# Will this change to a Trainium2 kernel pass its check?

The kernel runs 3 model parts in a row (siglip, confl, internlm) on the 8 cores of one Trainium2 chip. It is written with Tile and Bass and kept as a source tree under src/, which a build step joins into one file. The check builds it, runs it in the instruction-level simulator with the race detector on, and compares the outputs with a reference. The source before the change passes.

## The change

~~~diff
--- a/src/common/outputs.py
+++ b/src/common/outputs.py
@@ -4,10 +4,9 @@
         out = full[256 * h : 256 * h + 256, w * g : w * g + w].rearrange("(u r i) w -> r u i w", u=2, r=8)
         part = src[32 * g : 32 * g + 32, :].rearrange_multi_partition("(u i) w -> u i w", u=2)
         nc.gpsimd.remote_dma_broadcast_einops(out, part, remote_sem=sem, local_sem=s.sent, repeat="R u i w -> S R u i w")
-def send_blocks(nc, s, full, src, sem):
-    out = full.rearrange("(r i) (q w) -> r i q w", r=8, q=8)
+def send_blocks(nc, s, every, src, sem):
     part = src.rearrange_multi_partition("(q i) w -> q i w", q=8)
-    nc.gpsimd.remote_dma_broadcast_einops(out, part, remote_sem=sem, local_sem=s.sent, repeat="R q i w -> S R i q w")
+    nc.gpsimd.remote_dma_broadcast_einops(every, part, remote_sem=sem, local_sem=s.sent, repeat="R q i w -> S (R i) q w")
 def store(eng, out, full):
     view = lambda t: t.rearrange("(p r) c -> p (r c)", p=128)
     eng.dma_start(out=view(out), in_=view(full))
--- a/src/common/plan.py
+++ b/src/common/plan.py
@@ -23,6 +23,7 @@
                 ("recv0", [128, 2, 1152], BF), ("recv1", [128, 2, 1152], BF), ("hid0", [128, 5, 256], BF), ("hid1", [128, 5, 256], BF))
     yield chain(22528, 50176, ("h1", [128, 9, 512], BF), ("xnat", [128, 4, 1152], BF), ("xn1_0", [128, 1152], BF), ("xn1_1", [128, 1152], BF),
                 ("st1", [128, 4, 3, 6], F), ("mv1", [128, 4, 2], F), ("nx1", [128, 2, 2], F), ("nw1", [128, 2, 2, 2], F), ("x64", [64, 1152], BF))
+    yield chain(50176, 55296, ("y2all", [128, 8, 256], BF))
     yield chain(55296, 67776, ("qT", [128, 2, 512], BF), ("kT", [128, 2, 512], BF), ("V", [128, 4, 144], BF), ("P", [128, 3, 512], BF),
                 ("PT", [128, 2, 512], BF), ("mixT", [128, 2, 512], BF), ("sm", [128, 4, 4], F))
     yield chain(67776, 86272, ("cs", [128, 2, 4, 32], BF), ("cexp", [128, 8, 128], BF), ("cosT", [128, 512], BF), ("sinT", [128, 512], BF), ("swap", [128, 128], BF),
@@ -42,6 +43,6 @@
     yield chain(128480, 144864, ("iw_qkv", [128, 16, 512], BF))
     yield chain(175584, SLAB, ("kTc", [128, 128, 128], BF), ("ics", [128, 2, 64], BF))
     yield chain(55296, 67776, ("rowS", [1, 5632], BF))
-    yield chain(191968, 208352, ("rowT", [1, 1920], BF))
+    yield chain(191968, 208352, ("rowT", [1, 1920], BF), ("sg_qkv", [128, 3, 9, 144], BF))
     yield chain(86272, 94464, ("normS", [128, 2, 288], BF), ("normL", [128, 8, 256], BF))
 
--- a/src/schedule.py
+++ b/src/schedule.py
@@ -16,8 +16,8 @@
 ACT = mybir.ActivationFunctionType
 BF = mybir.dt.bfloat16
 TAIL = "junk hI it1 it2 rot vN snew qb qI sT im isum iP iPb idiag iPT hall1 ident ident32 ics iw_qkv kTc xown recv0 sel selg brow st mv tot nw tmp0 normO gsum y1_0 y1_1"
-LAST = "vN idiag iPT v0 v1 v2 v3 mixI iw_o part0 recv0 perm y1_1 sel y2"
-LATER = "y2 mixI y1_0 hI it1 it2 rot vN snew qb qI sT im isum iP iPb idiag iPT".split()
+LAST = "vN idiag iPT v0 v1 v2 v3 mixI iw_o part0 recv0 perm y1_1 sel y2 y2all"
+LATER = "y2 y2all mixI y1_0 hI it1 it2 rot vN snew qb qI sT im isum iP iPb idiag iPT".split()
 def prologue(nc, a, s, stream, ins, vs, vc, vt):
     splan.vectors(vs, ins)
     vectors.load(nc.scalar, vs, a["rowS"], s.vec_in)
@@ -163,7 +163,7 @@
         a.place(table)
     s, stream = Sems(tc), Stream(tc)
     vs, vc, vt = vectors.Vectors(), vectors.Columns(), vectors.Vectors()
-    full = [nc.dram_tensor(f"full{i}", list(o.shape), BF) for i, o in enumerate(outs)]
+    full = [nc.dram_tensor(f"full{i}", list(o.shape), BF) for i, o in enumerate(outs[0:2])]
     with tc.tile_critical(name="blocks", done={(s.fin, 1): a.listed(None, range(8), LATER) + [full[0][:, :]]}):
         prologue(nc, a, s, stream, ins, vs, vc, vt)
         later_loads(nc, a, s, stream, ins)
@@ -178,13 +178,13 @@
             nc.sync.wait_ge(sem, n)
         nc.sync.nop().then_inc(s.fin1, 1)
     outputs.store(nc.sync, outs[1], full[1])
-    with tc.tile_critical(name="last", done={(s.fin2, 1): a.listed(LAST, (0, 1, 2, 3, 5, 6)) + [full[2][:, :]]}):
+    with tc.tile_critical(name="last", done={(s.fin2, 1): a.listed(LAST, (0, 1, 2, 3, 5, 6))}):
         mix.values(nc, a, s, stream)
         mix.project(nc, a, s, stream)
         mix.collect(nc, a, s, 7)
-        outputs.send_blocks(nc, s, full[2], a["y2"][:, :], s.last)
+        outputs.send_blocks(nc, s, a["y2all"][:, :, :], a["y2"][:, :], s.last)
         nc.gpsimd.wait_ge(s.sent, 16 * (1 + 24 + 12 + 16 + 1 + 1))
         nc.gpsimd.wait_ge(s.last, 16)
         nc.gpsimd.nop().then_inc(s.fin2, 1)
-    outputs.store(nc.sync, outs[2], full[2])
+    nc.sync.dma_start(out=outs[2][:, :], in_=a["y2all"][:, :, :].rearrange("p q w -> p (q w)"))
 
--- a/src/siglip/layer.py
+++ b/src/siglip/layer.py
@@ -4,23 +4,23 @@
 from src.siglip.config import D, DH, EPS, FF, K, W
 ACT = mybir.ActivationFunctionType
 def start(nc, a, s, stream, rows, finish):
-    qkv.fold(nc, a, s, stream)
     for pair in range(2):
         for j in range(2):
             entry.statistics(nc, a, 2 * pair + j, stream.at(plan.X0 + 2 * pair + j))
         entry.normalize(nc, a, s, pair)
         if pair == 0:
-            qkv.scale(nc, a, s, 0)
+            qkv.scale(nc, a, s, stream, 0)
         for j in range(2):
             entry.turn(nc, a, s, 2 * pair + j)
             entry.keep(nc, a, s, 2 * pair + j)
         if pair == 0:
-            qkv.scale_k(nc, a, s)
+            qkv.scale_k(nc, a, s, stream)
             finish()
-            qkv.biases(nc, a, s, rows)
         else:
-            qkv.scale(nc, a, s, 2)
+            qkv.scale(nc, a, s, stream, 2)
         qkv.keys(nc, a, s, pair)
+    qkv.fold(nc, a, s, stream)
+    qkv.biases(nc, a, s, rows)
     qkv.keep(nc, a, s)
     qkv.values(nc, a, s)
     entry.residual(nc, a, s)
--- a/src/siglip/qkv.py
+++ b/src/siglip/qkv.py
@@ -5,7 +5,7 @@
 ACT = mybir.ActivationFunctionType
 BANKS = (4, 7, 5, 6)
 def fold(nc, a, s, stream):
-    t, w, ps, bias = nc.tensor, a["sw_qkv"], a.f32(4, 6), a["biasA"]
+    t, w, ps, bias = nc.tensor, a["sw_qkv"], a.f32(0, 6), a["biasA"]
     t.wait_ge(s.col_act, 1)
     for i in range(3):
         t.wait_ge(*stream.at(plan.WQ + i))
@@ -13,27 +13,25 @@
             out = ps[0:DH, 2 * i + hd : 2 * i + hd + 1]
             for c in range(K):
                 x = t.matmul(out, w[:, i, c, hd * DH : hd * DH + DH], bias[:, c : c + 1], start=c == 0, stop=c == K - 1, skip_group_check=True)
-        x.then_inc(s.fold_pe, 1)
-def scale(nc, a, s, i):
-    w = a["sw_qkv"][:, i, :, :]
+    x.then_inc(s.fold_pe, 1)
+def scale(nc, a, s, stream, i):
     nc.vector.wait_ge(s.col_act, 1)
-    nc.vector.wait_ge(s.fold_pe, i + 1)
-    nc.vector.tensor_tensor(w, w, a["gainA"][:, :].unsqueeze(2).broadcast_to([128, K, QKV]), ALU.mult).then_inc(s.fold_w, 1)
-def scale_k(nc, a, s):
-    nc.scalar.wait_ge(s.fold_pe, 2)
+    nc.vector.wait_ge(*stream.at(plan.WQ + i))
+    gain = a["gainA"][:, :].unsqueeze(2).broadcast_to([128, K, QKV])
+    nc.vector.tensor_tensor(a["sg_qkv"][:, i, :, :], a["sw_qkv"][:, i, :, :], gain, ALU.mult).then_inc(s.fold_w, 1)
+def scale_k(nc, a, s, stream):
+    nc.scalar.wait_ge(s.col_act, 1)
+    nc.scalar.wait_ge(*stream.at(plan.WK))
     for c in range(K):
-        w = a["sw_qkv"][:, 1, c, :]
-        x = nc.scalar.activation(w, w, ACT.Copy, scale=a["gainA"][:, c : c + 1])
+        x = nc.scalar.activation(a["sg_qkv"][:, 1, c, :], a["sw_qkv"][:, 1, c, :], ACT.Copy, scale=a["gainA"][:, c : c + 1])
     x.then_inc(s.fold_k, 1)
 def biases(nc, a, s, rows):
-    nc.vector.wait_ge(s.fold_pe, 3)
-    nc.vector.tensor_tensor(a["qkvb"][0:DH, :], a.f32(4, 6)[0:DH, :], rows[0:DH, 0:6], ALU.add).then_inc(s.fold_dve, 1)
+    nc.vector.wait_ge(s.fold_pe, 1)
+    nc.vector.tensor_tensor(a["qkvb"][0:DH, :], a.f32(0, 6)[0:DH, :], rows[0:DH, 0:6], ALU.add).then_inc(s.fold_dve, 1)
 def keys(nc, a, s, h):
-    t, h1, w = nc.tensor, a["h1"], a["sw_qkv"]
+    t, h1, w = nc.tensor, a["h1"], a["sg_qkv"]
     t.wait_ge(s.n1_act, 2 * h + 2)
     t.wait_ge(s.n1_evd, 2 * h + 2)
-    if not h:
-        t.wait_ge(s.fold_dve, 1)
     for g in range(4):
         i, hd = g // 2, g % 2
         t.wait_ge(*((s.fold_w, 1), (s.fold_k, 1))[i])
@@ -46,14 +44,16 @@
         i, hd = g // 2, g % 2
         ps, b = a.f32(BANKS[g])[0:DH, :], a["qkvb"][0:DH, g : g + 1]
         if i:
+            nc.scalar.wait_ge(s.fold_dve, 1)
             nc.scalar.wait_ge(s.qk_pe, 5 + g)
             nc.scalar.activation(a["kT"][0:DH, hd, :], ps, ACT.Identity, bias=b).then_inc(s.qk_act, 1)
         else:
             nc.vector.wait_ge(s.qk_pe, 5 + g)
             nc.vector.tensor_scalar(a["qT"][0:DH, hd, :], ps, b, SCALE, ALU.add, ALU.mult).then_inc(s.qk_dve, 1)
 def values(nc, a, s):
-    t, h1, w = nc.tensor, a["h1"], a["sw_qkv"]
+    t, h1, w = nc.tensor, a["h1"], a["sg_qkv"]
     t.wait_ge(s.fold_w, 2)
+    t.wait_ge(s.fold_dve, 1)
     for u in range(4):
         ps = a.f32(u, QKV)
         for c in range(K):
~~~

## Review

The diff moves the bias fold after the keys, adds a scaled weight tile sg_qkv beside rowT, and adds y2all at 50176. Which tiles are placed in which byte ranges of src/common/plan.py before the change?

~~~text
$ cat -n src/common/plan.py | sed -n '1,60p'
1	from concourse import mybir
2	BF, F = mybir.dt.bfloat16, mybir.dt.float32
3	SLAB = 208896
4	def chain(o, end, *items):
5	    out = {}
6	    for name, shape, dtype in items:
7	        n = 4 if dtype == F else 2
8	        for s in shape[1:]:
9	            n *= s
10	        out[name] = (o, shape, dtype)
11	        o += -(-n // 32) * 32
12	    assert o <= end, (items[0][0], o, end)
13	    return out
14	def tables():
15	    yield chain(0, 2176, ("ident", [128, 128], BF), ("sel", [128, 2, 32], BF), ("gsum", [128, 128], F), ("selg", [4, 128], BF), ("perm", [128, 128], BF),
16	                ("fold", [128, 32], F), ("ident32", [128, 128], F), ("junk", [128, 8], F))
17	    yield chain(2176, 11072, ("biasA", [128, 9], BF), ("gainA", [128, 9], F), ("colC", [128, 96], BF), ("vecS", [128, 64], F), ("vecC", [128, 96], F), ("taps", [128, 15], F),
18	                ("brow", [4, 8, 288], BF), ("qkvb", [128, 6], F))
19	    yield chain(11072, 22528, ("xown", [128, 2, 288], F), ("xn0", [128, 288], BF), ("xn1", [128, 288], BF), ("tmp0", [128, 288], F), ("tmp1", [128, 288], F),
20	                ("normO", [128, 2, 256], BF), ("hsend0", [128, 288], BF), ("hsend1", [128, 288], BF), ("st", [128, 2, 6], F),
21	                ("mv", [128, 2, 2], F), ("tot", [128, 2, 4], F), ("nw", [128, 2, 2, 4], F), ("y0_0", [128, 288], BF), ("y0_1", [128, 288], BF), ("y1_0", [128, 256], BF), ("y1_1", [128, 256], BF), ("y2", [128, 256], BF))
22	    yield chain(22528, 55296, ("hall0", [128, 8, 288], BF), ("hall1", [128, 8, 288], BF), ("part0", [128, 2, 1152], BF), ("part1", [128, 2, 1152], BF),
23	                ("recv0", [128, 2, 1152], BF), ("recv1", [128, 2, 1152], BF), ("hid0", [128, 5, 256], BF), ("hid1", [128, 5, 256], BF))
24	    yield chain(22528, 50176, ("h1", [128, 9, 512], BF), ("xnat", [128, 4, 1152], BF), ("xn1_0", [128, 1152], BF), ("xn1_1", [128, 1152], BF),
25	                ("st1", [128, 4, 3, 6], F), ("mv1", [128, 4, 2], F), ("nx1", [128, 2, 2], F), ("nw1", [128, 2, 2, 2], F), ("x64", [64, 1152], BF))
26	    yield chain(55296, 67776, ("qT", [128, 2, 512], BF), ("kT", [128, 2, 512], BF), ("V", [128, 4, 144], BF), ("P", [128, 3, 512], BF),
27	                ("PT", [128, 2, 512], BF), ("mixT", [128, 2, 512], BF), ("sm", [128, 4, 4], F))
28	    yield chain(67776, 86272, ("cs", [128, 2, 4, 32], BF), ("cexp", [128, 8, 128], BF), ("cosT", [128, 512], BF), ("sinT", [128, 512], BF), ("swap", [128, 128], BF),
29	                ("diag", [128, 15, 128], BF), ("uT", [128, 526], BF), ("qraw", [128, 512], BF), ("kraw", [128, 512], BF), ("vraw", [128, 2, 256], BF), ("rt", [128, 2, 256], F),
30	                ("sig", [128, 2, 256], F), ("cst", [128, 4, 6], F), ("cmv", [128, 4, 2], F), ("csq", [128, 2, 4], F), ("ctot", [128, 2, 4], F), ("cstall", [128, 8, 8], F), ("cn", [128, 4, 128], BF))
31	    yield chain(67776, 86272, ("hI", [128, 8, 128], BF), ("it1", [128, 384], F), ("it2", [128, 384], F), ("rot", [128, 384], F), ("vN", [128, 128], BF),
32	                ("snew", [128, 2], F), ("qb", [128, 256], BF), ("qI", [128, 128, 2], BF), ("sT", [128, 256], F), ("im", [128, 4], F), ("isum", [128, 8], F),
33	                ("iP", [128, 2, 128], F), ("iPb", [128, 2, 128], BF), ("idiag", [128, 2, 128], BF), ("iPT", [128, 128, 2], BF), ("mixI", [128, 256], BF))
34	    yield chain(77536, 86272, ("rowL", [4, 10, 256], BF))
35	    yield chain(94880, 128480, ("sw_qkv", [128, 3, 9, 144], BF), ("sw_o", [72, 2, 1152], BF), ("sw_up", [128, 9, 538], BF), ("sw_down", [128, 5, 1152], BF))
36	    yield chain(94464, 102656, ("v0", [128, 32, 128], BF))
37	    yield chain(144864, 153056, ("v1", [128, 32, 128], BF))
38	    yield chain(102656, 110848, ("iw_o", [128, 2, 2048], BF))
39	    yield chain(112096, 128480, ("v2", [128, 32, 128], BF), ("v3", [128, 32, 128], BF))
40	    yield chain(128480, 175584, ("cw_f1up", [128, 8, 512], BF), ("cw_f1down", [128, 4, 1024], BF), ("cw_qkv", [128, 3, 8, 128], BF), ("cw_o", [128, 1, 1024], BF),
41	                ("cw_pw1", [128, 2, 8, 128], BF), ("cw_pw2", [128, 1, 1024], BF), ("cw_f2up", [128, 8, 512], BF), ("cw_f2down", [128, 4, 1024], BF))
42	    yield chain(128480, 144864, ("iw_qkv", [128, 16, 512], BF))
43	    yield chain(175584, SLAB, ("kTc", [128, 128, 128], BF), ("ics", [128, 2, 64], BF))
44	    yield chain(55296, 67776, ("rowS", [1, 5632], BF))
45	    yield chain(191968, 208352, ("rowT", [1, 1920], BF))
46	    yield chain(86272, 94464, ("normS", [128, 2, 288], BF), ("normL", [128, 8, 256], BF))
~~~

plan.py places y2all at 50176 to 54272, over hid0 (from 50176) and hid1 (from 52736). sg_qkv would start at 191968 + 1920 x 2 = 195808, inside kTc (175584 to 208352). Hazards so far: kTc's load over sg_qkv, and y2all over hid0 and hid1. When does schedule.py start the loads and layers?

~~~text
$ cat -n src/schedule.py | sed -n '1,80p'
1	from concourse import mybir
2	from src.common import consts, outputs, own, plan, vectors
3	from src.common.arena import Arena
4	from src.common.sems import Sems
5	from src.common.stream import Stream
6	from src.common.warm import table, warm
7	from src.confl import attn, chain, conv, ff, tables
8	from src.confl import plan as cplan
9	from src.confl import qkv as cqkv
10	from src.internlm import keys, mix, scores, spread
11	from src.internlm import plan as iplan
12	from src.internlm import qkv as iqkv
13	from src.siglip import entry
14	from src.siglip import layer as siglip
15	from src.siglip import plan as splan
16	ACT = mybir.ActivationFunctionType
17	BF = mybir.dt.bfloat16
18	TAIL = "junk hI it1 it2 rot vN snew qb qI sT im isum iP iPb idiag iPT hall1 ident ident32 ics iw_qkv kTc xown recv0 sel selg brow st mv tot nw tmp0 normO gsum y1_0 y1_1"
19	LAST = "vN idiag iPT v0 v1 v2 v3 mixI iw_o part0 recv0 perm y1_1 sel y2"
20	LATER = "y2 mixI y1_0 hI it1 it2 rot vN snew qb qI sT im isum iP iPb idiag iPT".split()
21	def prologue(nc, a, s, stream, ins, vs, vc, vt):
22	    splan.vectors(vs, ins)
23	    vectors.load(nc.scalar, vs, a["rowS"], s.vec_in)
24	    splan.load(nc, a, stream, ins)
25	    consts.make(nc, a, s)
26	    splan.load_rest(nc, a, stream, ins)
27	    pid = nc.sync.partition_id()
28	    cplan.load(nc, a, stream, ins, pid)
29	    cplan.vectors(vc, vt, ins, pid)
30	    iplan.vectors(vc, ins)
31	    vectors.load(nc.sync, vt, a["rowT"], s.vec_in3)
32	    vectors.load_columns(nc.sync, vc, a["colC"], s.vec_in2)
33	    iplan.keys(nc, a, stream, ins, 0)
34	    nc.tensor.wait_ge(s.con_dve, 1)
35	    ps, loaded = a.f32(7, vs.w), (s.vec_in, 16 * len(vs.loads))
36	    vectors.columns(nc, a, vs, a["rowS"], ps, loaded, s.vec_pe, slice(0, 18))
37	    nc.scalar.wait_ge(s.vec_pe, 1)
38	    nc.scalar.copy(a["biasA"][:, :], ps[:, 0:9])
39	    nc.scalar.copy(a["gainA"][:, :], ps[:, 9:18]).then_inc(s.col_act, 1)
40	    entry.residual_load(nc, a, s, ins, nc.gpsimd.partition_id())
41	    nc.tensor.wait_ge(s.col_act, 1)
42	    vectors.columns(nc, a, vs, a["rowS"], ps, loaded, s.vec_pe, slice(18, None))
43	def later_loads(nc, a, s, stream, ins):
44	    nc.sync.wait_ge(s.gat[1], 48)
45	    nc.sync.wait_ge(s.vec_pe, 3)
46	    iplan.keys(nc, a, stream, ins, 1)
47	    iplan.weights(nc, a, stream, ins)
48	    iplan.last(nc, a, stream, ins)
49	    nc.sync.wait_ge(s.dn_pe, 40)
50	    nc.sync.wait_ge(s.gat[1], 64)
51	    iplan.values(nc, a, stream, ins)
52	def blocks(nc, a, s, stream, vs, vc, vt, full):
53	    S, C = (lambda n: a["vecS"][:, vs.col[n] :]), (lambda n: a["vecC"][:, vc.col[n] :])
54	    C1 = lambda n: C(n)[:, 0:1]
55	    key = lambda c: keys.chunk(nc, a, s, stream, c, (4, 7))
56	    got = lambda h, k, row, factor: chain.collect(nc, a, s, h, k, cplan.ROW[row][1], factor, stream.at(cplan.ROW[row][0]))
57	    take = lambda h: chain.handover(nc, a, s, h, 1, 288, stream.at(splan.BD))
58	    go = lambda h, k, n: chain.settle(nc, a, s, h, k, n)
59	    out = lambda h, k: own.launch(nc, a, s, h, k, 256)
60	    def finish():
61	        vectors.keep(nc, a.f32(7, vs.w), a["vecS"][:, 0 : vs.w], (s.vec_pe, 2), s.vec_dve)
62	        for eng in (nc.scalar, nc.vector, nc.tensor):
63	            eng.wait_ge(s.vec_dve, 1)
64	    siglip.start(nc, a, s, stream, S("b_q"), finish)
65	    siglip.mixes(nc, a, s, stream)
66	    table(nc, a, ACT.Gelu_apprx_tanh, 0)
67	    sgo = lambda h: siglip.settle(nc, a, s, h)
68	    up_bias = a["vecS"][:, vs.col["b_up"] : vs.col["b_up"] + 4], S("b_up_t")
69	    siglip.up(nc, a, s, stream, 0, up_bias, {1: lambda: siglip.collect(nc, a, s, stream, 1), 2: lambda: sgo(1), 4: lambda: own.launch(nc, a, s, 1, 0, 288)})
70	    nc.tensor.wait_ge(s.at_x, 4)
71	    vectors.columns(nc, a, vt, a["rowT"], a.f32(4, 15), (s.vec_in3, 16), s.vec_pe)
72	    vectors.keep(nc, a.f32(4, 15), a["taps"][:, :], (s.vec_pe, 3), s.vec_dve)
73	    vectors.keep(nc, a["colC"][:, 0 : vc.w], a["vecC"][:, 0 : vc.w], (s.vec_in2, 16 * len(vc.loads)), s.vec_dve)
74	    for eng in (nc.scalar, nc.vector):
75	        eng.wait_ge(s.vec_dve, 3)
76	    tables.expand(nc, a, s, stream, a["taps"])
77	    siglip.down(nc, a, s, stream, 0, {})
78	    nc.tensor.wait_ge(s.vec_dve, 3)
79	    tables.norms(nc, a, s, stream)
80	    nc.vector.wait_ge(s.tab_act, 7)
~~~

schedule.py loads keys part 0 in the prologue (line 33) and part 1 on the sync queue after gat[1] 48 and vec_pe 3 (lines 44 to 46). Which bytes of kTc does each part write, and does part 0 reach 195808?

~~~text
$ cat -n src/internlm/plan.py | sed -n '1,70p'
1	KEYS = 42
2	W = KEYS + 8
3	WO, ICOS, ISIN = range(W + 6, W + 9)
4	VALS = W + 9
5	KB, VB = 16, 32
6	def vectors(vec, ins):
7	    for t in range(2):
8	        vec.add(f"ilm_g{t}", ins["internlm_g_a"][1024 * t : 1024 * t + 1024], 8)
9	def keys(nc, a, stream, ins, part):
10	    src = ins["internlm_k_past"].rearrange("b k s e -> s (b k) e")
11	    for c in range(4 * part, 4 * part + 4):
12	        stream.load(nc.sync, KEYS + c, a["kTc"][:, KB * c : KB * c + KB, :], src[:, KB * c : KB * c + KB, :])
13	def values(nc, a, stream, ins):
14	    src = ins["internlm_v_past"].rearrange("b k s e -> s (b k) e")
15	    for c in range(4):
16	        stream.load(nc.sync, VALS + c, a[f"v{c}"][:, :, :], src[:, VB * c : VB * c + VB, :])
17	def weights(nc, a, stream, ins):
18	    lo, i = 0, W
19	    for n in ("w_q", "w_k", "w_v"):
20	        w = ins[f"internlm_{n}"]
21	        for t in range(2):
22	            out = a["iw_qkv"][:, 8 * t : 8 * t + 8, lo : lo + w.shape[1]]
23	            stream.load(nc.sync, i, out, w[1024 * t : 1024 * t + 1024, :].rearrange("(p c) n -> p c n", c=8))
24	            i += 1
25	        lo += w.shape[1]
26	def last(nc, a, stream, ins):
27	    stream.load(nc.sync, WO, a["iw_o"][:, :, :], ins["internlm_w_o"].rearrange("(g p) n -> p g n", p=128))
28	    for i, n in ((ICOS, "cos"), (ISIN, "sin")):
29	        stream.load(nc.sync, i, a["ics"][:, i - ICOS, :], ins[f"internlm_{n}"].broadcast_to([128, 64]))
~~~

schedule.py calls siglip start with the finish hook and later the mixes. This is qkv.py before the change: which PSUM banks, semaphores and tiles do the fold, keys, keep and values use?

~~~text
$ cat -n src/siglip/qkv.py | sed -n '1,80p'
1	from concourse import mybir
2	from src.siglip import plan
3	from src.siglip.config import DH, HEADS, K, QKV, SCALE
4	ALU = mybir.AluOpType
5	ACT = mybir.ActivationFunctionType
6	BANKS = (4, 7, 5, 6)
7	def fold(nc, a, s, stream):
8	    t, w, ps, bias = nc.tensor, a["sw_qkv"], a.f32(4, 6), a["biasA"]
9	    t.wait_ge(s.col_act, 1)
10	    for i in range(3):
11	        t.wait_ge(*stream.at(plan.WQ + i))
12	        for hd in range(HEADS):
13	            out = ps[0:DH, 2 * i + hd : 2 * i + hd + 1]
14	            for c in range(K):
15	                x = t.matmul(out, w[:, i, c, hd * DH : hd * DH + DH], bias[:, c : c + 1], start=c == 0, stop=c == K - 1, skip_group_check=True)
16	        x.then_inc(s.fold_pe, 1)
17	def scale(nc, a, s, i):
18	    w = a["sw_qkv"][:, i, :, :]
19	    nc.vector.wait_ge(s.col_act, 1)
20	    nc.vector.wait_ge(s.fold_pe, i + 1)
21	    nc.vector.tensor_tensor(w, w, a["gainA"][:, :].unsqueeze(2).broadcast_to([128, K, QKV]), ALU.mult).then_inc(s.fold_w, 1)
22	def scale_k(nc, a, s):
23	    nc.scalar.wait_ge(s.fold_pe, 2)
24	    for c in range(K):
25	        w = a["sw_qkv"][:, 1, c, :]
26	        x = nc.scalar.activation(w, w, ACT.Copy, scale=a["gainA"][:, c : c + 1])
27	    x.then_inc(s.fold_k, 1)
28	def biases(nc, a, s, rows):
29	    nc.vector.wait_ge(s.fold_pe, 3)
30	    nc.vector.tensor_tensor(a["qkvb"][0:DH, :], a.f32(4, 6)[0:DH, :], rows[0:DH, 0:6], ALU.add).then_inc(s.fold_dve, 1)
31	def keys(nc, a, s, h):
32	    t, h1, w = nc.tensor, a["h1"], a["sw_qkv"]
33	    t.wait_ge(s.n1_act, 2 * h + 2)
34	    t.wait_ge(s.n1_evd, 2 * h + 2)
35	    if not h:
36	        t.wait_ge(s.fold_dve, 1)
37	    for g in range(4):
38	        i, hd = g // 2, g % 2
39	        t.wait_ge(*((s.fold_w, 1), (s.fold_k, 1))[i])
40	        ps = a.f32(BANKS[g])[0:DH, h * 256 : h * 256 + 256]
41	        for c in range(K):
42	            x = t.matmul(ps, w[:, i, c, hd * DH : hd * DH + DH], h1[:, c, h * 256 : h * 256 + 256], start=c == 0, stop=c == K - 1, skip_group_check=True)
43	        x.then_inc(s.qk_pe, 1)
44	def keep(nc, a, s):
45	    for g in range(4):
46	        i, hd = g // 2, g % 2
47	        ps, b = a.f32(BANKS[g])[0:DH, :], a["qkvb"][0:DH, g : g + 1]
48	        if i:
49	            nc.scalar.wait_ge(s.qk_pe, 5 + g)
50	            nc.scalar.activation(a["kT"][0:DH, hd, :], ps, ACT.Identity, bias=b).then_inc(s.qk_act, 1)
51	        else:
52	            nc.vector.wait_ge(s.qk_pe, 5 + g)
53	            nc.vector.tensor_scalar(a["qT"][0:DH, hd, :], ps, b, SCALE, ALU.add, ALU.mult).then_inc(s.qk_dve, 1)
54	def values(nc, a, s):
55	    t, h1, w = nc.tensor, a["h1"], a["sw_qkv"]
56	    t.wait_ge(s.fold_w, 2)
57	    for u in range(4):
58	        ps = a.f32(u, QKV)
59	        for c in range(K):
60	            x = t.matmul(ps, h1[:, c, u * 128 : u * 128 + 128], w[:, 2, c, :], start=c == 0, stop=c == K - 1)
61	        x.then_inc(s.v_pe, 1)
62	        eng, sem = ((nc.scalar, s.v_act), (nc.vector, s.v_dve))[u % 2]
63	        eng.wait_ge(s.v_pe, u + 1)
64	        (eng.tensor_copy if u % 2 else eng.copy)(a["V"][:, u, 0:QKV], ps).then_inc(sem, 1)
~~~

In entry.py, which PSUM banks do turn and residual use, on which engines, and with which waits around the moved fold?

~~~text
$ cat -n src/siglip/entry.py | sed -n '1,80p'
1	from concourse import bass, mybir
2	from src.common.rsqrt import rsqrt
3	from src.siglip import plan
4	from src.siglip.config import EPS, K, W
5	ALU = mybir.AluOpType
6	CUT = 5
7	def statistics(nc, a, t, loaded):
8	    v, x, st = nc.vector, a["xnat"][:, t, :], a["st1"][:, t, :, :]
9	    v.wait_ge(*loaded)
10	    for i in range(3):
11	        v.bn_stats(st[:, i, :], x[:, i * 384 : i * 384 + 384])
12	    v.drain()
13	    v.bn_aggr(a["mv1"][:, t, :], st)
14	def normalize(nc, a, s, pair):
15	    v, mv, nx = nc.vector, a["mv1"], a["nx1"][:, pair, :]
16	    v.drain()
17	    v.tensor_scalar(nx, mv[:, 2 * pair : 2 * pair + 2, 1], -1.0, -EPS, ALU.mult, ALU.add)
18	    r = rsqrt(v, nx, a["nw1"][:, pair, :, :])
19	    v.drain()
20	    for j in range(2):
21	        t = 2 * pair + j
22	        if pair:
23	            v.wait_ge(s.n1_pe, 2 * j + 2)
24	        v.tensor_scalar(a[f"xn1_{j}"][:, :], a["xnat"][:, t, :], mv[:, t, 0:1], r[:, j : j + 1], ALU.subtract, ALU.mult).then_inc(s.n1_dve, 1)
25	def turn(nc, a, s, t):
26	    p, xn = nc.tensor, a[f"xn1_{t % 2}"][:, :].rearrange("r (p c) -> r c p", c=K)
27	    p.wait_ge(s.n1_dve, t + 1)
28	    for first, last, b, sem in ((0, CUT, 0, s.n1_act), (CUT, K, 2, s.n1_evd)):
29	        if t > 1:
30	            p.wait_ge(sem, t - 1)
31	        for c in range(first, last):
32	            o = (c - first) * 128
33	            i = p.transpose(a.b16(b + t % 2)[:, o : o + 128], xn[:, c, :], a["ident"][:, :])
34	        i.then_inc(s.n1_pe, 1)
35	def keep(nc, a, s, t):
36	    out = a["h1"][:, :, t * 128 : t * 128 + 128]
37	    view = lambda b, n: a.b16(b + t % 2)[:, 0 : n * 128].rearrange("p (c t) -> p c t", c=n)
38	    nc.scalar.wait_ge(s.n1_pe, 2 * t + 1)
39	    nc.scalar.copy(out[:, 0:CUT, :], view(0, CUT)).then_inc(s.n1_act, 1)
40	    nc.vector.wait_ge(s.n1_pe, 2 * t + 2)
41	    nc.vector.tensor_copy(out[:, CUT:K, :], view(2, K - CUT)).then_inc(s.n1_evd, 1)
42	def residual_load(nc, a, s, ins, pid):
43	    for t in range(4):
44	        nc.gpsimd.dma_start(out=a["x64"][16 * t : 16 * t + 16, :], in_=ins["siglip_x"][bass.ds(pid * 16 + 128 * t, 16), :]).then_inc(s.res_in, 16)
45	def residual(nc, a, s):
46	    nc.tensor.wait_ge(s.res_in, 64)
47	    nc.tensor.wait_ge(s.qk_act, 2)
48	    for h in range(2):
49	        ps, r = a.f32(5 + h, W), slice(32 * h, 32 * h + 32)
50	        for g in range(4):
51	            i = nc.tensor.matmul(ps[32 * g : 32 * g + 32, :], a["ident"][r, r], a["x64"][r, W * g : W * g + W], start=True, stop=True, skip_group_check=True)
52	        i.then_inc(s.res_pe, 1)
53	        nc.scalar.wait_ge(s.res_pe, h + 1)
54	        nc.scalar.copy(a["xown"][:, h, 0:W], ps).then_inc(s.res_act, 1)
~~~

schedule.py runs mix.values, mix.project and mix.collect before y2 is sent. Which engine writes y2, and which waits order it before the send?

~~~text
$ cat -n src/internlm/mix.py | sed -n '1,80p'
1	from src.common import exchange
2	from src.common.exchange import ARRIVE
3	from src.internlm import plan
4	from src.internlm.config import B
5	def values(nc, a, s, stream):
6	    t, ps = nc.tensor, a.f32(5, 256)
7	    out = ps.rearrange("p (g b) -> p b g", g=2)
8	    t.matmul(ps, a["vN"][:, :], a["idiag"][:, :, :].rearrange("p g b -> p (g b)"), start=True, stop=False, skip_group_check=True)
9	    t.wait_ge(s.il_dve, 7)
10	    for b in range(B):
11	        part, c = divmod(b, plan.VB)
12	        if c == 0:
13	            t.wait_ge(*stream.at(plan.VALS + part))
14	        x = t.matmul(out[:, b, :], a[f"v{part}"][:, c, :], a["iPT"][:, b, :], start=False, stop=b == B - 1, skip_group_check=True)
15	    x.then_inc(s.il_pe, 1)
16	    nc.vector.wait_ge(s.il_pe, 7)
17	    nc.vector.tensor_copy(a["mixI"][:, :], ps).then_inc(s.il_dve, 1)
18	def project(nc, a, s, stream):
19	    t, part = nc.tensor, flat(a["part0"])
20	    t.wait_ge(*stream.at(plan.WO))
21	    t.wait_ge(s.il_dve, 8)
22	    for n, bank in enumerate((0, 1, 2, 3)):
23	        for g in range(2):
24	            x = t.matmul(a.f32(bank), a["mixI"][:, g * 128 : g * 128 + 128], a["iw_o"][:, g, n * 512 : n * 512 + 512], start=g == 0, stop=g == 1)
25	        x.then_inc(s.il_pe, 1)
26	        eng, sem = ((nc.scalar, s.il_act), (nc.vector, s.il_dve))[n % 2]
27	        eng.wait_ge(s.il_pe, 8 + n)
28	        (eng.tensor_copy if n % 2 else eng.copy)(part[:, n * 512 : n * 512 + 512], a.f32(bank)).then_inc(sem, 1)
29	    nc.gpsimd.wait_ge(s.il_act, 5)
30	    nc.gpsimd.wait_ge(s.il_dve, 10)
31	    exchange.scatter(nc, s, flat(a["recv0"]).unsqueeze(1), part.unsqueeze(1), s.sct[0][0])
32	def flat(t):
33	    return t.rearrange("p u f -> p (u f)")[:, 0:2048]
34	def collect(nc, a, s, arrived):
35	    t, ps, recv = nc.tensor, a.f32(6, 256), flat(a["recv0"])
36	    t.matmul(ps, a["perm"][:, :], a["y1_1"][:, :], start=True, stop=False, skip_group_check=True)
37	    t.wait_ge(s.sct[0][0], ARRIVE * arrived)
38	    for z in range(2):
39	        for g in range(4):
40	            x = t.matmul(ps[32 * g : 32 * g + 32, :], a["sel"][:, z, :], recv[:, (2 * g + z) * 256 : (2 * g + z) * 256 + 256], start=False, stop=z == 1, skip_group_check=True)
41	    x.then_inc(s.il_pe, 1)
42	    nc.vector.wait_ge(s.il_pe, 12)
43	    nc.vector.tensor_copy(a["y2"][:, :], ps).then_inc(s.il_dve, 1)
44	    nc.gpsimd.wait_ge(s.il_dve, 11)
~~~

Part 1 of the keys fills 191968 to 208352 behind vec_pe 3, which PE reaches after values. New hazards: biases writes qkvb on vector and keep reads it there next with no drain or fold_dve wait; bank 0 between turn, fold and values; y2all over hid. What do the docs say on drain?

~~~text
$ grep -rnE 'drain|same engine|same-engine|pipelin' docs
(library or docs, not printed)
~~~

schedule.py will send into y2all of every peer while hid0 and hid1 share its bytes. Where in src/ are hid0, hid1 and the hid tiles written and read?

~~~text
$ grep -rnE 'hid|ARRIVE|remote_dma' src
src/internlm/mix.py:2:from src.common.exchange import ARRIVE
src/internlm/mix.py:37:    t.wait_ge(s.sct[0][0], ARRIVE * arrived)
src/internlm/qkv.py:3:from src.common.exchange import ARRIVE
src/internlm/qkv.py:18:    v.wait_ge(s.gat[1], ARRIVE * arrived)
src/internlm/qkv.py:19:    nc.scalar.wait_ge(s.gat[1], ARRIVE * arrived)
src/common/outputs.py:6:        nc.gpsimd.remote_dma_broadcast_einops(out, part, remote_sem=sem, local_sem=s.sent, repeat="R u i w -> S R u i w")
src/common/outputs.py:10:    nc.gpsimd.remote_dma_broadcast_einops(out, part, remote_sem=sem, local_sem=s.sent, repeat="R q i w -> S R i q w")
src/common/mlp.py:3:from src.common.exchange import ARRIVE
src/common/mlp.py:6:    t, hall, hid = nc.tensor, a[f"hall{h}"], a[f"hid{h}"]
src/common/mlp.py:7:    t.wait_ge(s.gat[h], ARRIVE * arrived)
src/common/mlp.py:17:        nc.scalar.activation(hid[0:rows, m, :], ps[0:rows, :], func, bias=bias(m)[0:rows, 0:1]).then_inc(s.up_act, 1)
src/common/plan.py:23:                ("recv0", [128, 2, 1152], BF), ("recv1", [128, 2, 1152], BF), ("hid0", [128, 5, 256], BF), ("hid1", [128, 5, 256], BF))
src/common/own.py:3:from src.common.exchange import ARRIVE
src/common/own.py:14:        t.wait_ge(s.sct[h][u], ARRIVE * (k + 1))
src/common/own.py:52:    nc.gpsimd.wait_ge(s.gat[h], ARRIVE * (k + 1))
src/common/exchange.py:1:ARRIVE = 16
src/common/exchange.py:3:    return nc.gpsimd.remote_dma_broadcast_einops(out, src, remote_sem=sem, local_sem=s.sent, repeat="R p f -> S p R f")
src/common/exchange.py:5:    return nc.gpsimd.remote_dma_broadcast_einops(out, src, remote_sem=sem, local_sem=s.sent, rearrange="R (S i) u f -> S (R i) u f")
src/common/exchange.py:8:    assert i.ins.remote_sem_inc() == ARRIVE, i.ins.remote_sem_inc()
src/confl/ff.py:9:    lhs = lambda m, u: a[f"hid{h}"][:, m, u * 128 : u * 128 + 128]
src/confl/conv.py:3:from src.common.exchange import ARRIVE
src/confl/conv.py:14:    t.wait_ge(s.gat[h], ARRIVE * arrived)
src/confl/conv.py:45:    v.wait_ge(s.conv, ARRIVE)
src/confl/qkv.py:3:from src.common.exchange import ARRIVE
src/confl/qkv.py:12:    t.wait_ge(s.gat[h], ARRIVE * arrived)
src/siglip/layer.py:37:    nc.gpsimd.wait_ge(s.free, exchange.ARRIVE)
src/siglip/layer.py:59:    lhs = lambda m, u: a[f"hid{h}"][0 : FF[m], m, u * 128 : u * 128 + 128]
~~~

The docs grep pointed to docs/trainium-docs/engines/02-vector-engine.md lines 313 to 349, on dependent operations of one vector queue with no semaphore between them and on what counts as a held instruction. Does a wait on another engine's semaphore protect the later read of qkvb?

~~~text
$ cat -n docs/trainium-docs/engines/02-vector-engine.md | sed -n '311,375p'
(library or docs, not printed)
~~~

New order: fold follows keys on PE, so qk_pe 5 proves nothing of biases. For kTc's load over sg_qkv, vec_pe passes through vectors.py: how do columns and keep there increment vec_pe and vec_dve?

~~~text
$ cat -n src/common/vectors.py | sed -n '1,80p'
1	class Vectors:
2	    def __init__(self):
3	        self.n, self.w, self.col, self.loads, self.cuts = 0, 0, {}, [], []
4	    def add(self, name, ap, k=1, blocks=1):
5	        n = ap.shape[0]
6	        self.col[name] = self.w
7	        self.loads.append((self.n, n, ap))
8	        for b in range(blocks):
9	            m = n // blocks
10	            for c in range(k):
11	                self.cuts.append((self.w, self.n + b * m + c, m // k, k))
12	                self.w += 1
13	        self.n += n
14	class Columns:
15	    def __init__(self):
16	        self.w, self.col, self.loads = 0, {}, []
17	    def add(self, name, ap, k=1):
18	        self.col[name] = self.w
19	        self.loads.append((self.w, k, ap))
20	        self.w += k
21	def load_columns(eng, vec, tile, sem):
22	    for lo, k, ap in vec.loads:
23	        eng.dma_start(out=tile[:, lo : lo + k], in_=ap.rearrange("(p k) -> p k", k=k)).then_inc(sem, 16)
24	def load(eng, vec, row, sem):
25	    for lo, n, ap in vec.loads:
26	        eng.dma_start(out=row[:, lo : lo + n], in_=ap.rearrange("(r n) -> r n", r=1)).then_inc(sem, 16)
27	def columns(nc, a, vec, row, ps, loaded, sem, part=slice(None)):
28	    t, one = nc.tensor, a["ident"][0:1, 0:1]
29	    if not part.start:
30	        t.matmul(ps, a["ident"][:, :], a["sel"][:, 0, 16:17].broadcast_to([128, vec.w]), start=True, stop=True, skip_group_check=True)
31	    t.wait_ge(*loaded)
32	    for w, lo, n, k in vec.cuts[part]:
33	        x = t.matmul(ps[0:n, w : w + 1], row[:, lo : lo + (n - 1) * k + 1 : k], one, start=True, stop=True, skip_group_check=True)
34	    x.then_inc(sem, 1)
35	def keep(nc, ps, out, ready, sem):
36	    nc.vector.wait_ge(*ready)
37	    nc.vector.tensor_copy(out, ps).then_inc(sem, 1)
38	def spread(nc, a, banks, rows, out, loaded, pe, act):
39	    t, n, W = nc.tensor, rows.shape[1], rows.shape[2]
40	    per = 512 // W
41	    for load in loaded:
42	        t.wait_ge(*load)
43	    for j in range(0, n, per):
44	        ps, k = a.f32(banks[j // per]), min(per, n - j)
45	        if j // per > 1:
46	            t.wait_ge(act[0], act[1] + j // per - 1)
47	        for i in range(k):
48	            x = t.matmul(ps[:, i * W : i * W + W], a["selg"][:, :], rows[:, j + i, :], start=True, stop=True, skip_group_check=True)
49	        x.then_inc(pe[0], 1)
50	        nc.scalar.wait_ge(pe[0], pe[1] + j // per + 1)
51	        nc.scalar.copy(out[:, j : j + k, :], ps[:, 0 : k * W].rearrange("p (i w) -> p i w", i=k)).then_inc(act[0], 1)
~~~

y2all shares bytes with hid0 and hid1, which src/common/mlp.py line 17 writes. In which engines and with which waits does mlp.py read and write hid, and does its down send close the last reader before part0 is scattered?

~~~text
$ cat -n src/common/mlp.py | sed -n '1,60p'
1	from concourse import mybir
2	from src.common import exchange, tokens
3	from src.common.exchange import ARRIVE
4	ACT = mybir.ActivationFunctionType
5	def up(nc, a, s, h, n, K, w, sizes, func, bias, arrived, loaded, hooks):
6	    t, hall, hid = nc.tensor, a[f"hall{h}"], a[f"hid{h}"]
7	    t.wait_ge(s.gat[h], ARRIVE * arrived)
8	    t.wait_ge(*loaded)
9	    for m, rows in enumerate(sizes):
10	        ps = a.f32((n + m) % 2, 256)
11	        if n + m > 1:
12	            t.wait_ge(s.up_act, n + m - 1)
13	        for c in range(K):
14	            i = t.matmul(ps[0:rows, :], w(c, m), tokens.half(hall, c), start=c == 0, stop=c == K - 1)
15	        i.then_inc(s.up_pe, 1)
16	        nc.scalar.wait_ge(s.up_pe, n + m + 1)
17	        nc.scalar.activation(hid[0:rows, m, :], ps[0:rows, :], func, bias=bias(m)[0:rows, 0:1]).then_inc(s.up_act, 1)
18	        hooks.get(m, lambda: None)()
19	def pieces(D):
20	    return [(u, lo, min(512, D - lo)) for u in range(2) for lo in range(0, D, 512)]
21	def down(nc, a, s, h, n, D, lhs, sizes, w, ready, loaded, both, hooks, only=range(6)):
22	    t, part, count = nc.tensor, a[f"part{h}"], len(pieces(D)) // 2
23	    t.wait_ge(*loaded)
24	    t.wait_ge(s.dn_act, n[1])
25	    t.wait_ge(s.dn_dve, n[2])
26	    for q, (u, lo, cols) in enumerate(pieces(D)):
27	        if q not in only:
28	            continue
29	        ps, dve = a.f32(2 + q % 2, cols), both and q % 2
30	        if q > 1:
31	            t.wait_ge(*((s.dn_dve, n[2] + q // 2) if dve else (s.dn_act, n[1] + (q // 2 if both else q - 1))))
32	        for m, rows in enumerate(sizes):
33	            if q == 0 or (u == 1 and lo == 0):
34	                t.wait_ge(*ready[m] if q == 0 else ready[-1])
35	            i = t.matmul(ps, lhs(m, u), w[0:rows, m, lo : lo + cols], start=m == 0, stop=m == len(sizes) - 1)
36	        i.then_inc(s.dn_pe, 1)
37	        eng = nc.vector if dve else nc.scalar
38	        eng.wait_ge(s.dn_pe, n[0] + q + 1)
39	        out = part[:, u, lo : lo + cols]
40	        (eng.tensor_copy(out, ps) if dve else eng.copy(out, ps)).then_inc(s.dn_dve if dve else s.dn_act, 1)
41	        hooks.get(q, lambda: None)()
42	        if q % count == count - 1:
43	            u and hooks.get("last", lambda: None)()
44	            nc.gpsimd.wait_ge(s.dn_act, n[1] + (q // 2 if both else q) + 1)
45	            nc.gpsimd.wait_ge(s.dn_dve, n[2] + ((q + 1) // 2 if both else 0))
46	            exchange.scatter(nc, s, a[f"recv{h}"][:, u : u + 1, 0:D], part[:, u : u + 1, 0:D], s.sct[h][u])
~~~

The encoding of the new send and its increments of s.last stay open. The strongest finding stays the vector queue: biases writes qkvb and the next vector operation, keep for g=0, reads it with neither drain nor fold_dve wait.

## Verdict

1. The change moves fold and biases behind keys(1), scales into sg_qkv, and sends y2 into y2all.
2. sg_qkv starts at 191968 + 1920 x 2 = 195808, in the range of kTc part 1. schedule.py line 45 holds that load for vec_pe 3, which PE increments at line 71 after values read sg_qkv. Closed.
3. Bank 0: keys(1) waits for n1_act 4 and n1_evd 4, so fold follows the transposes' copies; values now waits for fold_dve 1. Closed.
4. y2all covers hid0 and the first part of hid1. A peer sends after sct[0][0] reaches ARRIVE x 7; project scatters after il_dve 10, and PE read hid earlier in its order. Likely closed. The encoding of the new send and its s.last count were not shown; open.
5. qkvb: before, biases came ahead of the second pair's statistics, whose drain (entry.py line 12) separated it from keep. Now keep's g=0 follows on vector. It waits for qk_pe 5, which PE raises in keys(1) before fold, so it proves nothing of biases. Scalar gained a fold_dve wait, vector none. All operands start at partition 0, so 02-vector-engine.md lines 335 to 341 give no hold. This weighs most: the vector read of qkvb likely races with its write.

Forecast: data race.

## The check

~~~text
tile_stack_siglip_confl_internlm.py: 37 modules, 1341 lines
E   concourse.bass_interp.WorkerRaceCondition: Worker process crashed during simulation: 1 (exit code 1), 2 (exit code 1), 3 (exit code 1), 4 (exit code 1), 5 (exit code 1), 6 (exit code 1), 7 (exit code 1), 8 (exit code 1)
E   Worker 1 raised bass_rust.RaceCondition: Single-core race (core 0)
E   READ(timed_kernel/qkvb_109) without proper synchronization with prior op WRITE(timed_kernel/qkvb_109) which is DVE instruction #55, but this READ is only synchronized with DVE instructions through #53.
E   Prior Instruction I-702 : DVE TensorTensor wait:S[fold_pe]>=1 out=[dt.float32@timed_kernel/qkvb_109_set:[[6, 72], [1, 6]]] in=[dt.float32@bank0_set:[[512, 72], [1, 6]], dt.float32@timed_kernel/vecS_105_set+18:[[64, 72], [1, 6]]] op=AluOpType.add  update:S[fold_dve]++1 layer=timed_kernel
E   Current Instruction I-704 : DVE TensorScalarPtr wait:S[qk_pe]>=5 out=[dt.bfloat16@timed_kernel/qT_145_set:[[1024, 72], [1, 512]]] in=[dt.float32@bank4_set:[[512, 72], [1, 512]], dt.float32@timed_kernel/qkvb_109_set:[[6, 72], [1, 1]], 0.11785113] op0=AluOpType.add reverse0=False op1=AluOpType.mult reverse1=False apply_transpose=False is_tensor_scalar_addr=False is_scalar_tensor_tensor=False is_tensor_tensor_scan=False negate_second_output=False  update:S[qk_dve]++1 layer=timed_kernel
E   Prior WRITE AP: PhysicalAccessPattern(ap=[[6, 72], [1, 6]], offset=0, dtype=dt.float32, dynamic_ap_info=None, memref='timed_kernel/qkvb_109', memsetref='timed_kernel/qkvb_109_set', shape_register=None, bass_ap=None)
E   Current READ AP: PhysicalAccessPattern(ap=[[6, 72], [1, 1]], offset=0, dtype=dt.float32, dynamic_ap_info=None, memref='timed_kernel/qkvb_109', memsetref='timed_kernel/qkvb_109_set', shape_register=None, bass_ap=None)
E   Shadow view of prior WRITE:377
E   Shadow view of current READ:400
E   Prior Instruction Traceback:
E     File "test_sim_stack_siglip_confl_internlm.py", line 1161, in test_tile_stack_siglip_confl_internlm
E       _rtest()
E     File "test_sim_stack_siglip_confl_internlm.py", line 867, in test_tile_stack_siglip_confl_internlm
E       _ret = tile_stack_siglip_confl_internlm_kernel(tc, ins, outs)
E     File "src/main.py:6, in tile_stack_siglip_confl_internlm_kernel
E       schedule__run(tc, ins, outs)
E     File "src/schedule.py:170, in schedule__run
E       schedule__blocks(nc, a, s, stream, vs, vc, vt, full)
E     File "src/schedule.py:64, in schedule__blocks
E       siglip_layer__start(nc, a, s, stream, S("b_q"), finish)
E     File "src/siglip/layer.py:23, in siglip_layer__start
E       siglip_qkv__biases(nc, a, s, rows)
E     File "src/siglip/qkv.py:30, in siglip_qkv__biases
E       nc.vector.tensor_tensor(a["qkvb"][0:siglip_config__DH, :], a.f32(0, 6)[0:siglip_config__DH, :], rows[0:siglip_config__DH, 0:6], siglip_qkv__ALU.add).then_inc(s.fold_dve, 1)
E   Current Instruction Traceback:
E     File "test_sim_stack_siglip_confl_internlm.py", line 1161, in test_tile_stack_siglip_confl_internlm
E       _rtest()
E     File "test_sim_stack_siglip_confl_internlm.py", line 867, in test_tile_stack_siglip_confl_internlm
E       _ret = tile_stack_siglip_confl_internlm_kernel(tc, ins, outs)
E     File "src/main.py:6, in tile_stack_siglip_confl_internlm_kernel
E       schedule__run(tc, ins, outs)
E     File "src/schedule.py:170, in schedule__run
E       schedule__blocks(nc, a, s, stream, vs, vc, vt, full)
E     File "src/schedule.py:64, in schedule__blocks
E       siglip_layer__start(nc, a, s, stream, S("b_q"), finish)
E     File "src/siglip/layer.py:24, in siglip_layer__start
E       siglip_qkv__keep(nc, a, s)
E     File "src/siglip/qkv.py:52, in siglip_qkv__keep
E       nc.vector.tensor_scalar(a["qT"][0:siglip_config__DH, hd, :], ps, b, siglip_config__SCALE, siglip_qkv__ALU.add, siglip_qkv__ALU.mult).then_inc(s.qk_dve, 1)
E   caused by RuntimeError: in instruction I-704: OpDebugInfo(OpDebugInfoData { op_name: None, tensorizer_id: None, filename: Some("tile_stack_siglip_confl_internlm.py"), lineno: Some(1052), bass_funcname: Some("siglip_qkv__keep"), kernel_name: Some("test_tile_stack_siglip_confl_internlm:timed_kernel"), 
E   (The other workers' errors are in this exception's `raised`, and on stderr.)
1 failed
~~~

## Finding the cause

The check reports the pair named in the trace: DVE I-704 reads qkvb after I-702 wrote it, synchronized through DVE #53 while the write is #55. Which exact lines does keep hold in the changed qkv.py, and which engine branches wait for fold_dve?

~~~text
$ cat -n src/siglip/qkv.py | sed -n '26,66p'
26	        x = nc.scalar.activation(a["sg_qkv"][:, 1, c, :], a["sw_qkv"][:, 1, c, :], ACT.Copy, scale=a["gainA"][:, c : c + 1])
27	    x.then_inc(s.fold_k, 1)
28	def biases(nc, a, s, rows):
29	    nc.vector.wait_ge(s.fold_pe, 1)
30	    nc.vector.tensor_tensor(a["qkvb"][0:DH, :], a.f32(0, 6)[0:DH, :], rows[0:DH, 0:6], ALU.add).then_inc(s.fold_dve, 1)
31	def keys(nc, a, s, h):
32	    t, h1, w = nc.tensor, a["h1"], a["sg_qkv"]
33	    t.wait_ge(s.n1_act, 2 * h + 2)
34	    t.wait_ge(s.n1_evd, 2 * h + 2)
35	    for g in range(4):
36	        i, hd = g // 2, g % 2
37	        t.wait_ge(*((s.fold_w, 1), (s.fold_k, 1))[i])
38	        ps = a.f32(BANKS[g])[0:DH, h * 256 : h * 256 + 256]
39	        for c in range(K):
40	            x = t.matmul(ps, w[:, i, c, hd * DH : hd * DH + DH], h1[:, c, h * 256 : h * 256 + 256], start=c == 0, stop=c == K - 1, skip_group_check=True)
41	        x.then_inc(s.qk_pe, 1)
42	def keep(nc, a, s):
43	    for g in range(4):
44	        i, hd = g // 2, g % 2
45	        ps, b = a.f32(BANKS[g])[0:DH, :], a["qkvb"][0:DH, g : g + 1]
46	        if i:
47	            nc.scalar.wait_ge(s.fold_dve, 1)
48	            nc.scalar.wait_ge(s.qk_pe, 5 + g)
49	            nc.scalar.activation(a["kT"][0:DH, hd, :], ps, ACT.Identity, bias=b).then_inc(s.qk_act, 1)
50	        else:
51	            nc.vector.wait_ge(s.qk_pe, 5 + g)
52	            nc.vector.tensor_scalar(a["qT"][0:DH, hd, :], ps, b, SCALE, ALU.add, ALU.mult).then_inc(s.qk_dve, 1)
53	def values(nc, a, s):
54	    t, h1, w = nc.tensor, a["h1"], a["sg_qkv"]
55	    t.wait_ge(s.fold_w, 2)
56	    t.wait_ge(s.fold_dve, 1)
57	    for u in range(4):
58	        ps = a.f32(u, QKV)
59	        for c in range(K):
60	            x = t.matmul(ps, h1[:, c, u * 128 : u * 128 + 128], w[:, 2, c, :], start=c == 0, stop=c == K - 1)
61	        x.then_inc(s.v_pe, 1)
62	        eng, sem = ((nc.scalar, s.v_act), (nc.vector, s.v_dve))[u % 2]
63	        eng.wait_ge(s.v_pe, u + 1)
64	        (eng.tensor_copy if u % 2 else eng.copy)(a["V"][:, u, 0:QKV], ps).then_inc(sem, 1)
~~~

The check names one pair on worker 1 and the output says other workers' errors lie elsewhere. Does check.log show any race or error on another tile than qkvb?

~~~text
$ grep -rnE 'READ\(|WRITE\(|raised|SemaphoreRace|PsumBank' check.log
542:E   Worker 1 raised bass_rust.RaceCondition: Single-core race (core 0)
543:E   READ(timed_kernel/qkvb_109) without proper synchronization with prior op WRITE(timed_kernel/qkvb_109) which is DVE instruction #55, but this READ is only synchronized with DVE instructions through #53.
587:E   (The other workers' errors are in this exception's `raised`, and on stderr.)
~~~

check.log shows the same qkvb pair in each printed race line and no race on another tile. In keep the scalar branch waits for fold_dve at line 47 and the vector branch does not. Does a fold_dve wait in the vector branch let the check pass?

The message names I-704, the tensor_scalar at src/siglip/qkv.py line 52, reading qkvb, against I-702, the tensor_tensor at line 30 writing it. Both run on DVE; the write is DVE instruction #55 and the read is only synchronized through #53. The change moved biases from the first pair to the place just before keep (layer.py lines 23 and 24). Earlier, the second pair's statistics with its drain stood between them. Now the vector queue goes from the write straight to the read. The wait at line 51 is for qk_pe 5, which PE reaches in keys(1), before fold, so it says nothing of the write. The change added a fold_dve wait to the scalar branch (line 47) and none to the vector branch.

~~~diff
--- a/src/siglip/qkv.py
+++ b/src/siglip/qkv.py
@@ -48,6 +48,7 @@
             nc.scalar.wait_ge(s.qk_pe, 5 + g)
             nc.scalar.activation(a["kT"][0:DH, hd, :], ps, ACT.Identity, bias=b).then_inc(s.qk_act, 1)
         else:
+            nc.vector.wait_ge(s.fold_dve, 1)
             nc.vector.wait_ge(s.qk_pe, 5 + g)
             nc.vector.tensor_scalar(a["qT"][0:DH, hd, :], ps, b, SCALE, ALU.add, ALU.mult).then_inc(s.qk_dve, 1)
 def values(nc, a, s):
~~~

The wait for fold_dve 1 is met when I-702 completes, so the vector read of qkvb is ordered after its write and this race likely disappears. The kernel then likely passes; the encoding of the new y2all send, not settled by the lines read, is the main remaining risk.

~~~text
tile_stack_siglip_confl_internlm.py: 37 modules, 1342 lines
Relative error of output 0 in the simulator: 3.627e-03
Relative error of output 1 in the simulator: 4.877e-03
Relative error of output 2 in the simulator: 6.304e-03
1 passed
~~~

## Why

In src/siglip/qkv.py, biases writes qkvb on the vector queue and keep reads it there for qT. Before the change, keys(0) on PE waited for fold_dve before raising qk_pe, so keep's wait for qk_pe 5 covered that write; the second pair's statistics and drain also stood between, and no run separates the two. The change removed the wait from keys and moved fold and biases behind keys(1), so qk_pe 5 no longer implied the write; of keep's branches, only scalar gained a fold_dve wait. The check raised RaceCondition: the write was DVE instruction #55, the read synchronized through #53. Adding that wait to the vector branch made the check pass. In these runs, the vector read of qkvb raced when its wait could be met before the bias write and held when an awaited count implied that write.

Read before the verdict: src/common/plan.py:1-60, src/schedule.py:1-80, src/internlm/plan.py:1-70, src/siglip/qkv.py:1-80, src/siglip/entry.py:1-80, src/internlm/mix.py:1-80, docs/trainium-docs/engines/02-vector-engine.md:311-375, src/common/vectors.py:1-80, src/common/mlp.py:1-60.
